# Will this change to a Trainium2 kernel pass its check?

The kernel runs 3 model parts in a row (pe, gru, lumina) on the 8 cores of one Trainium2 chip. It is written with Tile and Bass and kept as a source tree under src/, which a build step joins into one file. The check builds it, runs it in the instruction-level simulator with the race detector on, and compares the outputs with a reference. The source before the change passes.

## The change

~~~diff
--- a/src/pe/front.py
+++ b/src/pe/front.py
@@ -3,9 +3,9 @@
 from src.lumina import load as l_load
 from src.pe import attention, ln_a, load, proj, qkv
 from src.pe import config as c
-PE = """H12 T0 H2 c0 c1 T1 c2 c3 c4 c5 B K0 T2 Q0 T3 V0 T4 T5 K1 k0 T6 Q1 q0 T7 V1 k1 T8 q1 T9 K2 k2
+PE = """H12 T0 H3 T1 H2 B K0 T2 Q0 T3 V0 c0 c1 T4 c2 c3 c4 c5 T5 K1 k0 T6 Q1 q0 T7 V1 k1 T8 q1 T9 K2 k2
         P0 Q2 P1 V2 P2 V3 q2 P3 V4 P4 h1 P5 h1"""
-ACT = "D0 D1 T0 T1 W c0 c1 T2 c2 c3 B K0 T3 c4 c5 Q0 V0 T4 T5 K1 T6 Q1 T7 V1 T8 T9 K2 Q2 V2 V3 V4"
+ACT = "T0 W T1 B K0 T2 Q0 D0 T3 V0 c0 c1 D1 T4 c2 c3 c4 c5 T5 K1 T6 Q1 T7 V1 T8 T9 K2 Q2 V2 V3 V4"
 DVE = """S0 G0 S1 N0 G1 S2 N1 A W G2 S3 N2 G3 S4 N3 G4 S5 N4 G5 S6 N5 G6 S7 N6 G7 S8 N7 G8 S9 N8 G9 k0 q0 N9 k1 q1 k2
          M0 M1 M2 M3 q2 M4 M5"""
 UNIT = {"K": lambda g: 2 * g, "Q": lambda g: 2 * g + 1}
@@ -31,7 +31,7 @@
                 ln_a.biases(nc, a, t, s, stream, tk)
             elif op in "Hh":
                 s.vv.wait(nc.tensor, 5 if op == "h" else 0)
-                warm(nc, a, t, i, 6 if op == "h" else 1)
+                warm(nc, a, t, i, 6 if op == "h" else 7)
             elif op == "c":
                 qkv.table_block(nc, a, t, k, s, i)
             elif op == "P":
--- a/src/pe/load.py
+++ b/src/pe/load.py
@@ -4,14 +4,17 @@
 VECS = (("pe_g_m", 0, 8), ("pe_b_m", 8, 8), ("pe_b_up", 16, 32))
 BC = ("pe_ls_a", "pe_b_o", "pe_ls_m", "pe_b_down")
 def first(nc, t, ins, stream):
-    k = {}
-    act, sp = nc.scalar, nc.sync
+    k = {"w": [], "cs": []}
+    sp, pool = nc.sync, nc.gpsimd
     x = ins["pe_x"].rearrange("(n p) d -> p n d", p=128)
+    weights = {0: (1, "pe_w_k"), 1: (0, "pe_w_q"), 2: (2, "pe_w_v")}
     for i in range(c.TILES):
         k["x", i] = stream.load(sp, t["x"][:, i, :], x[:, i, :])
-    k["w"] = [stream.load(act, t["wraw"][:, m, :, :], ins[name].rearrange("(p j) n -> p j n", j=8)) for m, name in ((1, "pe_w_k"), (0, "pe_w_q"), (2, "pe_w_v"))]
-    k["cs"] = [x for j, name in enumerate(("pe_cos", "pe_sin")) for x in rope.load(stream, act, ins[name], t["csrow"], j, ((0, 4), (512, 4), (1024, 2)))]
-    pool = nc.gpsimd
+        if i in weights:
+            m, name = weights[i]
+            k["w"].append(stream.load(sp, t["wraw"][:, m, :, :], ins[name].rearrange("(p j) n -> p j n", j=8)))
+        if i in (3, 4):
+            k["cs"] += rope.load(stream, sp, ins[("pe_cos", "pe_sin")[i - 3]], t["csrow"], i - 3, ((0, 4), (512, 4), (1024, 2)))
     k["gb"] = [stream.load(pool, t["gb_a"][:, j, :], ins[name].rearrange("(p j) -> p j", j=8)) for j, name in enumerate(("pe_g_a", "pe_b_a"))]
     k["bqk"] = [stream.load(pool, t["bqk"][:, j : j + 1], ins[name].rearrange("(p o) -> p o", o=1)) for j, name in enumerate(("pe_b_q", "pe_b_k"))]
     k["bv"] = stream.load(pool, t["bvraw"][:, :], ins["pe_b_v"][:].partition_broadcast(1))
--- a/src/pe/qkv.py
+++ b/src/pe/qkv.py
@@ -22,18 +22,19 @@
 def table_block(nc, a, t, k, s, x):
     j, at, w, tile = block(x)
     s.cd.wait(nc.tensor, 2 * j + 2)
+    s.cs.wait(nc.tensor, x - 3)
+    s.vv.wait(nc.tensor, 1 if x == 2 else 0)
     for n in range(w):
-        last = rope.transpose(nc, t["csdup"], j, tile + n, w, n, k.ident, a.bank(2 + x, 128 * w))
+        last = rope.transpose(nc, t["csdup"], j, tile + n, w, n, k.ident, a.bank(4 + x % 4, 128 * w))
     s.ct.up(last)
 def store_block(nc, a, t, s, x):
     j, at, w, _ = block(x)
     s.ct.wait(nc.scalar, x + 1)
-    s.cs.up(nc.scalar.copy(t[("cosT", "sinT")[j]][:, at : at + 128 * w], a.bank(2 + x, 128 * w)))
+    s.cs.up(nc.scalar.copy(t[("cosT", "sinT")[j]][:, at : at + 128 * w], a.bank(4 + x % 4, 128 * w)))
 def project(nc, a, t, s, m):
     col, at, n, _ = unit(m)
     s.ws.wait(nc.tensor, 8)
     s.ht.wait(nc.tensor, (at + n) // 128)
-    s.cs.wait(nc.tensor, m % 2 + 1)
     s.qb.wait(nc.tensor, m - 1)
     ps = a.bank(2 + m % 2, n)
     for ch in range(c.K):
@@ -66,7 +67,7 @@
     s.ws.wait(nc.tensor, 8)
     s.ht.wait(nc.tensor, 2 * v + 2)
     s.be.wait(nc.tensor, 3)
-    s.cs.wait(nc.tensor, v % 2 + 5)
+    s.cs.wait(nc.tensor, 4 if v else 0)
     s.vv.wait(nc.tensor, v - 1)
     for i in range(2):
         ps = a.bank(6 + v % 2, 128, at=128 * i)
~~~

## Review

The diff reorders the PE and ACT op strings in src/pe/front.py, changes the warm argument from 1 to 7, and moves table banks to 4 + x % 4. This look reads lines 1-80 of src/pe/front.py: what does each letter do, and in what order do the engines run?

~~~text
$ cat -n src/pe/front.py | sed -n '1,80p'
1	from src.common.sems import sems
2	from src.common.warm import warm
3	from src.lumina import load as l_load
4	from src.pe import attention, ln_a, load, proj, qkv
5	from src.pe import config as c
6	PE = """H12 T0 H2 c0 c1 T1 c2 c3 c4 c5 B K0 T2 Q0 T3 V0 T4 T5 K1 k0 T6 Q1 q0 T7 V1 k1 T8 q1 T9 K2 k2
7	        P0 Q2 P1 V2 P2 V3 q2 P3 V4 P4 h1 P5 h1"""
8	ACT = "D0 D1 T0 T1 W c0 c1 T2 c2 c3 B K0 T3 c4 c5 Q0 V0 T4 T5 K1 T6 Q1 T7 V1 T8 T9 K2 Q2 V2 V3 V4"
9	DVE = """S0 G0 S1 N0 G1 S2 N1 A W G2 S3 N2 G3 S4 N3 G4 S5 N4 G5 S6 N5 G6 S7 N6 G7 S8 N7 G8 S9 N8 G9 k0 q0 N9 k1 q1 k2
10	         M0 M1 M2 M3 q2 M4 M5"""
11	UNIT = {"K": lambda g: 2 * g, "Q": lambda g: 2 * g + 1}
12	def steps(order):
13	    for step in order.split():
14	        yield step[0], int(step[1:] or 0)
15	def section(tc, a, t, k, ins, stream):
16	    nc = tc.nc
17	    s = sems(tc, "pf", "vt vec bm be ws st ag ve rs hr tr ht cd ct cs pj qb rt t1 qc ro fr pv vv s mx nm nt st2 ex po ln rc nd pp wo fin")
18	    done = {}
19	    a.used.clear()
20	    with tc.tile_critical(name="pe_front", done=done):
21	        tk = load.first(nc, t, ins, stream)
22	        nc.scalar.preload_act_table_set("natural_log_exp_and_others")
23	        tk |= load.second(nc, t, ins, stream, tk)
24	        for i in range(c.TILES):
25	            ln_a.rstd(nc, t, k, s, i)
26	        qkv.frame(nc, t, s)
27	        for op, i in steps(PE):
28	            if op == "T":
29	                ln_a.transpose(nc, a, t, k, s, i)
30	            elif op == "B":
31	                ln_a.biases(nc, a, t, s, stream, tk)
32	            elif op in "Hh":
33	                s.vv.wait(nc.tensor, 5 if op == "h" else 0)
34	                warm(nc, a, t, i, 6 if op == "h" else 1)
35	            elif op == "c":
36	                qkv.table_block(nc, a, t, k, s, i)
37	            elif op == "P":
38	                attention.score_pair(nc, a, t, s, i)
39	            elif op == "V":
40	                qkv.values(nc, a, t, s, i)
41	            elif op in "KQ":
42	                qkv.project(nc, a, t, s, UNIT[op](i))
43	            else:
44	                qkv.rotate(nc, a, t, k, s, UNIT[op.upper()](i))
45	        for op, i in steps(ACT):
46	            if op == "D":
47	                qkv.duplicate(nc, t, s, stream, tk, i)
48	            elif op == "W":
49	                ln_a.scale_weights(nc, t, s, stream, tk, nc.scalar, range(3))
50	            elif op == "T":
51	                ln_a.evacuate(nc, a, t, s, i)
52	            elif op == "B":
53	                ln_a.store_biases(nc, a, t, s, stream, tk)
54	            elif op == "c":
55	                qkv.store_block(nc, a, t, s, i)
56	            elif op == "V":
57	                qkv.store_values(nc, a, t, s, i)
58	            else:
59	                qkv.add_bias(nc, a, t, s, UNIT[op](i))
60	        for op, i in steps(DVE):
61	            if op == "S":
62	                ln_a.stats(nc, t, s, stream, tk, i)
63	            elif op == "G":
64	                ln_a.aggregate(nc, t, s, i)
65	            elif op == "N":
66	                ln_a.normalize(nc, t, s, i)
67	            elif op == "M":
68	                attention.max_pair(nc, a, t, s, i)
69	            elif op == "A":
70	                ln_a.gain(nc, t, s, stream, tk)
71	            elif op == "W":
72	                ln_a.scale_weights(nc, t, s, stream, tk, nc.vector, range(3, 8))
73	            else:
74	                qkv.combine(nc, a, t, s, UNIT[op.upper()](i))
75	        attention.programs(nc, a, t, k, s)
76	        s.vv.wait(nc.sync, 5)
77	        s.ro.wait(nc.sync, 12)
78	        tk["w_down"] = load.down(nc, t, ins, stream, 1)
79	        tk |= l_load.modulation(nc, t, ins, stream)
80	        proj.fold_scale(nc, t, s, stream, tk)
~~~

The file showed the emission loops: PE runs T, B, H, c, K, Q, V in string order, and rotate k0 on PE; ACT runs D, T, W, B, c, K, Q, V. This look follows the qkv.py hunks: which semaphores and banks do table_block, store_block, project, rotate, values and their ACT partners use?

~~~text
$ cat -n src/pe/qkv.py | sed -n '1,80p'
1	from concourse import mybir
2	from src.common import rope
3	from src.pe import config as c
4	AF = mybir.ActivationFunctionType
5	ALU = mybir.AluOpType
6	def unit(m):
7	    at, n = c.GROUPS[m // 2]
8	    return (0 if m % 2 else 1), at, n, ("QA", "QB") if m % 2 else ("KA", "KB")
9	def frame(nc, t, s):
10	    s.rs.wait(nc.gpsimd, c.TILES)
11	    jobs = [(name, slice(half, half + 64), 0.0) for name, half in (("QA", 64), ("QB", 0), ("KA", 64), ("KB", 0))]
12	    for name, rows, value in jobs + [("KA", slice(64, 65), 1.0), ("KB", slice(0, 1), 1.0)]:
13	        s.fr.wait(nc.gpsimd, s.fr.n)
14	        s.fr.up(nc.gpsimd.memset(t[name][rows, :], value))
15	def duplicate(nc, t, s, stream, tk, j):
16	    for ticket in tk["cs"][3 * j : 3 * j + 3]:
17	        stream.need(nc.scalar, ticket)
18	    for h in range(2):
19	        s.cd.up(rope.duplicate(nc, t["csrow"], t["csdup"], c.TILES, j, h))
20	def block(x):
21	    return x // 3, *((0, 4, 0), (512, 4, 4), (1024, 2, 8))[x % 3]
22	def table_block(nc, a, t, k, s, x):
23	    j, at, w, tile = block(x)
24	    s.cd.wait(nc.tensor, 2 * j + 2)
25	    for n in range(w):
26	        last = rope.transpose(nc, t["csdup"], j, tile + n, w, n, k.ident, a.bank(2 + x, 128 * w))
27	    s.ct.up(last)
28	def store_block(nc, a, t, s, x):
29	    j, at, w, _ = block(x)
30	    s.ct.wait(nc.scalar, x + 1)
31	    s.cs.up(nc.scalar.copy(t[("cosT", "sinT")[j]][:, at : at + 128 * w], a.bank(2 + x, 128 * w)))
32	def project(nc, a, t, s, m):
33	    col, at, n, _ = unit(m)
34	    s.ws.wait(nc.tensor, 8)
35	    s.ht.wait(nc.tensor, (at + n) // 128)
36	    s.cs.wait(nc.tensor, m % 2 + 1)
37	    s.qb.wait(nc.tensor, m - 1)
38	    ps = a.bank(2 + m % 2, n)
39	    for ch in range(c.K):
40	        last = nc.tensor.matmul(ps, lhsT=t["wqkv"][:, col, ch, :], rhs=t["hT"][:, ch, at : at + n], start=ch == 0, stop=ch == c.K - 1)
41	    s.pj.up(last)
42	def add_bias(nc, a, t, s, m):
43	    col, at, n, _ = unit(m)
44	    s.be.wait(nc.scalar, 2)
45	    s.pj.wait(nc.scalar, m + 1)
46	    s.qb.up(nc.scalar.activation(t["qk0"][:, col, at : at + n], a.bank(2 + m % 2, n), AF.Identity, bias=t["beff"][:, col : col + 1]))
47	def rotate(nc, a, t, k, s, m):
48	    col, at, n, _ = unit(m)
49	    s.qb.wait(nc.tensor, m + 1)
50	    s.cs.wait(nc.tensor, 6)
51	    s.t1.wait(nc.tensor, m - 1)
52	    s.rt.up(nc.tensor.matmul(a.bank(4 + m % 2, n), lhsT=k.rot, rhs=t["qk0"][:, col, at : at + n], start=True, stop=True))
53	def combine(nc, a, t, s, m):
54	    col, at, n, names = unit(m)
55	    cols = slice(at, at + n)
56	    q, tmp = t["qk0"][:, col, cols], t["rope_tmp"][:, m % 2, 0:n]
57	    s.cs.wait(nc.vector, 6)
58	    s.rt.wait(nc.vector, m + 1)
59	    s.t1.up(nc.vector.tensor_tensor(out=tmp, in0=a.bank(4 + m % 2, n), in1=t["sinT"][:, cols], op=ALU.mult))
60	    s.qc.up(nc.vector.tensor_tensor(out=q, in0=q, in1=t["cosT"][:, cols], op=ALU.mult))
61	    s.qc.wait(nc.vector, m + 1)
62	    for h, name in enumerate(names):
63	        rows = slice(64 * h, 64 * h + 64)
64	        s.ro.up(nc.vector.tensor_tensor(out=t[name][rows, cols], in0=q[rows], in1=tmp[rows], op=ALU.add))
65	def values(nc, a, t, s, v):
66	    s.ws.wait(nc.tensor, 8)
67	    s.ht.wait(nc.tensor, 2 * v + 2)
68	    s.be.wait(nc.tensor, 3)
69	    s.cs.wait(nc.tensor, v % 2 + 5)
70	    s.vv.wait(nc.tensor, v - 1)
71	    for i in range(2):
72	        ps = a.bank(6 + v % 2, 128, at=128 * i)
73	        for ch in range(c.K):
74	            nc.tensor.matmul(ps, lhsT=t["hT"][:, ch, 128 * (2 * v + i) : 128 * (2 * v + i) + 128], rhs=t["wqkv"][:, 2, ch, :], start=ch == 0, stop=False)
75	        last = nc.tensor.matmul(ps, lhsT=t["ones"][0:1, :], rhs=t["bvrow"][:, :], start=False, stop=True)
76	    s.pv.up(last)
77	def store_values(nc, a, t, s, v):
78	    s.pv.wait(nc.scalar, v + 1)
79	    out = t["V"][:, 2 * v : 2 * v + 2, :].rearrange("p n (x d) -> p n x d", x=3)[:, :, 0::2, :]
80	    s.vv.up(nc.scalar.copy(out, a.bank(6 + v % 2, 256).rearrange("p (n x d) -> p n x d", n=2, x=2)))
~~~

Table blocks now land in banks 4 to 7: c0 and c4 in 4, c1 and c5 in 5, c2 in 6, c3 in 7, where rotate (line 52) uses 4 and 5 and values (line 72) uses 6 and 7. Open: reuse of banks 4-7, the moved loads, csdup timing, warm length. This look opens src/pe/ln_a.py, reached from the T, B and W ops: which banks and semaphores do they use?

~~~text
$ cat -n src/pe/ln_a.py | sed -n '1,80p'
1	from concourse import mybir
2	from src.common import norm
3	from src.pe import config as c
4	AF = mybir.ActivationFunctionType
5	ALU = mybir.AluOpType
6	def gain(nc, t, s, stream, tk):
7	    stream.need(nc.vector, tk["gb"][0])
8	    s.vec.up(nc.vector.tensor_copy(t["gain"][:, :], t["gb_a"][:, 0, :]))
9	def biases(nc, a, t, s, stream, tk):
10	    pe = nc.tensor
11	    for ticket in [tk["gb"][1]] + tk["w"] + [tk["bv"]]:
12	        stream.need(pe, ticket)
13	    s.ht.wait(pe, 2)
14	    b_a = t["gb_a"][:, 1, :]
15	    for m in range(2):
16	        for ch in range(c.K):
17	            pe.matmul(a.bank(1, 1, at=m), lhsT=t["wraw"][:, m, ch, :], rhs=b_a[:, ch : ch + 1], start=ch == 0, stop=ch == c.K - 1)
18	    row = a.bank(1, 128, rows=slice(0, 1), at=64)
19	    for ch in range(c.K):
20	        pe.matmul(row, lhsT=b_a[:, ch : ch + 1], rhs=t["wraw"][:, 2, ch, :], start=ch == 0, stop=False)
21	    s.bm.up(pe.matmul(row, lhsT=t["ones"][0:1, 0:1], rhs=t["bvraw"][:, :], start=False, stop=True))
22	def store_biases(nc, a, t, s, stream, tk):
23	    for ticket in tk["bqk"]:
24	        stream.need(nc.scalar, ticket)
25	    s.bm.wait(nc.scalar, 1)
26	    for m in range(2):
27	        s.be.up(nc.scalar.activation(t["beff"][:, m : m + 1], a.bank(1, 1, at=m), AF.Identity, bias=t["bqk"][:, m : m + 1]))
28	    s.be.up(nc.scalar.copy(t["bvrow"][:, :], a.bank(1, 128, rows=slice(0, 1), at=64)))
29	def scale_weights(nc, t, s, stream, tk, eng, chunks):
30	    s.vec.wait(eng, 1)
31	    for ticket in tk["w"]:
32	        stream.need(eng, ticket)
33	    for ch in chunks:
34	        out, w, g = t["wqkv"][:, :, ch, :], t["wraw"][:, :, ch, :], t["gain"][:, ch : ch + 1]
35	        if eng is nc.scalar:
36	            s.ws.up(eng.activation(out, w, AF.Copy, scale=g))
37	        else:
38	            s.ws.up(eng.tensor_scalar(out, w, g, None, ALU.mult))
39	def stats(nc, t, s, stream, tk, i):
40	    stream.need(nc.vector, tk["x", i])
41	    raw = t["raw"][:, i % 2, :]
42	    for j in range(2):
43	        s.st.up(nc.vector.bn_stats(out=raw[:, 6 * j : 6 * j + 6], in_=t["x"][:, i, 512 * j : 512 * j + 512]))
44	def aggregate(nc, t, s, i):
45	    s.st.wait(nc.vector, 2 * i + 2)
46	    s.ag.up(nc.vector.bn_aggr(out=t["mv"][:, i, :], in_=t["raw"][:, i % 2, :]))
47	def rstd(nc, t, k, s, i):
48	    s.ag.wait(nc.gpsimd, i + 1)
49	    s.rs.up(norm.rstd(nc, t["mv"][:, i, 1:2], t["rs"][:, i : i + 1], k.mhalf[:, 0:1], c.EPS, s.ve))
50	def normalize(nc, t, s, i):
51	    s.rs.wait(nc.vector, i + 1)
52	    s.tr.wait(nc.vector, i - 2)
53	    s.hr.up(norm.normalize(nc, t[f"hrow{i % 3}"][:, :], t["x"][:, i, :], t["mv"][:, i, 0:1], t["rs"][:, i : i + 1]))
54	def transpose(nc, a, t, k, s, i):
55	    s.hr.wait(nc.tensor, i + 1)
56	    s.ht.wait(nc.tensor, i - 1)
57	    s.be.wait(nc.tensor, 3 if i == 3 else 0)
58	    ps, h = a.bank_bf(i % 2), t[f"hrow{i % 3}"]
59	    for ch in range(c.K):
60	        last = nc.tensor.transpose(ps[:, 128 * ch : 128 * ch + 128], h[:, ch :: c.K], k.ident)
61	    s.tr.up(last)
62	def evacuate(nc, a, t, s, i):
63	    s.tr.wait(nc.scalar, i + 1)
64	    ps = a.bank_bf(i % 2).rearrange("p (c r) -> p c r", c=c.K)
65	    s.ht.up(nc.scalar.copy(t["hT"][:, :, 128 * i : 128 * i + 128], ps))
~~~

ln_a.py shows T on banks 0 and 1 guarded by ht (line 56) and be (line 57), and B on bank 1 guarded by ht 2; these do not touch banks 4 to 7. The diff changes the last argument of warm in front.py from 1 to 7: where is warm defined, and what does that argument select?

~~~text
$ grep -rnE 'warm\(|def bank|bank_bf|used' src
src/pe/front.py:19:    a.used.clear()
src/pe/front.py:34:                warm(nc, a, t, i, 6 if op == "h" else 1)
src/pe/ln_m.py:11:    s.vt.up(nc.tensor.transpose(a.bank_bf(3, 48, at=64), t["vrow"][:, :], k.ident[0:48, 0:48]))
src/pe/ln_m.py:14:    s.vec.up(nc.scalar.copy(t["vec"][:, :], a.bank_bf(3, 48, at=64)))
src/pe/ln_m.py:52:            ps = a.bank_bf(4 + ch // 5, 96, at=128 * (ch % 5))
src/pe/ln_m.py:60:            last = nc.tensor.transpose(a.bank_bf(3 - j // 2, 128, at=128 * (j % 2)), h[:, 128 * j : 128 * j + 128], k.ident)
src/pe/ln_m.py:75:            scale(nc, t, s, eng, ch, t["h2T"][:, ch, 0:96], a.bank_bf(4 + ch // 5, 96, at=128 * (ch % 5)))
src/pe/ln_m.py:80:                scale(nc, t, s, eng, 4 * f + j, t["h2T"][:, 4 * f + j, 96:160], a.bank_bf(3 - j // 2, 64, at=128 * (j % 2) + 64 * f))
src/pe/ln_a.py:58:    ps, h = a.bank_bf(i % 2), t[f"hrow{i % 3}"]
src/pe/ln_a.py:64:    ps = a.bank_bf(i % 2).rearrange("p (c r) -> p c r", c=c.K)
src/pe/attention.py:42:            last = nc.tensor.transpose(a.bank_bf(u % 3, 128, rows=row, at=128 * i), t["nmx"][:, tile(b, i), h : h + 1], k.ident)
src/pe/attention.py:50:        last = nc.vector.tensor_copy(t["Q" + x][row, BLOCKS[b] : BLOCKS[b] + Q], a.bank_bf(u % 3, 256, rows=row))
src/pe/back.py:8:    a.used.clear()
src/gru/drive.py:4:    ps = a.bank_bf(0, 768)
src/gru/drive.py:14:    ps = a.bank_bf(3, 192)
src/common/warm.py:1:def warm(nc, a, t, n, bank=7, times=4):
src/common/arena.py:9:    def __init__(self, used):
src/common/arena.py:11:        self.used = used
src/common/arena.py:13:        self.used.add(name)
src/common/arena.py:22:        self.used = set()
src/common/arena.py:23:        self.t = Tensors(self.used)
src/common/arena.py:34:    def bank(self, i, cols=BANK, rows=slice(0, 128), at=0):
src/common/arena.py:37:        self.used.add(i // 2)
src/common/arena.py:39:    def bank_bf(self, i, cols=2 * BANK, rows=slice(0, 128), at=0):
src/common/arena.py:48:        names = [n for n in self.used if n not in but]
src/lumina/mod.py:10:    s.ct.up(pe.transpose(a.bank_bf(2, 12), t["lvrow"][:, :], k.ident[0:12, 0:12]))
src/lumina/mod.py:19:    s.cs.up(nc.scalar.activation(t["condb"][:, :], a.bank_bf(2, 12), AF.Silu))
src/lumina/fold.py:6:    ps = a.bank_bf(5, 4)
src/lumina/ln.py:18:    ps = a.bank_bf(1, 192)
src/lumina/ln.py:25:    ps = a.bank_bf(1, 384)
src/lumina/attention.py:13:        ps = a.bank_bf(2, 256)
~~~

The grep placed warm in src/common/warm.py line 1, with default bank 7, and a.bank in src/common/arena.py lines 34-39. The argument changed in the diff is thus the PSUM bank. What does warm write and read there, with what waits?

~~~text
$ cat -n src/common/warm.py | sed -n '1,12p'
1	def warm(nc, a, t, n, bank=7, times=4):
2	    ones = t["ones"][:, :].unsqueeze(1).broadcast_to([128, times, 128])
3	    for _ in range(n):
4	        last = nc.tensor.matmul(a.bank(bank, 128 * times).rearrange("p (n c) -> p n c", n=times), lhsT=t["ones"][:, :], rhs=ones, start=True, stop=True)
5	    return last
~~~

The grep placed the bank helpers in src/common/arena.py at lines 34 and 39, used by the table blocks, warm and values of the diff. How is a bank placed in PSUM, and how are SBUF tiles such as csrow and csdup handed out?

~~~text
$ cat -n src/common/arena.py | sed -n '1,60p'
1	from concourse import mybir
2	BF = mybir.dt.bfloat16
3	F32 = mybir.dt.float32
4	SIZE = {BF: 2, F32: 4}
5	REGIONS = {"A": (0, 65536), "B": (65536, 65536), "C": (131072, 16384), "D": (147456, 65344)}
6	TOTAL = 212800
7	BANK = 512
8	class Tensors(dict):
9	    def __init__(self, used):
10	        super().__init__()
11	        self.used = used
12	    def __getitem__(self, name):
13	        self.used.add(name)
14	        return super().__getitem__(name)
15	class Arena:
16	    def __init__(self, nc):
17	        self.nc = nc
18	        base = -(-nc.sbuf_base // 32) * 32
19	        self.slab = nc.alloc_sbuf_tensor("arena_slab", [128, TOTAL], mybir.dt.uint8)
20	        self.base = base
21	        self.pairs = [nc.alloc_psum_tensor(f"banks{2 * i}{2 * i + 1}", [128, 2 * BANK], F32) for i in range(4)]
22	        self.used = set()
23	        self.t = Tensors(self.used)
24	    def place(self, plan):
25	        for name, (region, offset, shape, dtype) in plan.items():
26	            start, room = REGIONS[region]
27	            size = SIZE[dtype]
28	            for n in shape[1:]:
29	                size *= n
30	            assert offset % 32 == 0 and offset + size <= room, (name, offset, size, room)
31	            assert name not in self.t, name
32	            self.t[name] = self.nc.alloc_sbuf_tensor_at(name, list(shape), dtype, offset=self.base + start + offset)
33	        return self.t
34	    def bank(self, i, cols=BANK, rows=slice(0, 128), at=0):
35	        start = BANK * (i % 2) + at
36	        assert start + cols <= 2 * BANK
37	        self.used.add(i // 2)
38	        return self.pairs[i // 2][rows, start : start + cols]
39	    def bank_bf(self, i, cols=2 * BANK, rows=slice(0, 128), at=0):
40	        return self.bank(i, cols // 2, rows, at // 2).bitcast(BF)
41	    def whole(self, *names):
42	        out = []
43	        for n in names:
44	            x = self.pairs[n] if isinstance(n, int) else dict.__getitem__(self.t, n)
45	            out.append(x[tuple(slice(None) for _ in x.shape)])
46	        return out
47	    def touched(self, *but):
48	        names = [n for n in self.used if n not in but]
49	        return self.whole(*sorted(names, key=str))
~~~

warm writes 512 columns of its bank from ones with no ACT reader; the five warm matmuls after T0 land in bank 7, and store_block c3 reads that bank only after later PE work. D0 and D1 now run late on ACT: where are csrow and csdup placed, what lies beside them, and what is GROUPS?

~~~text
$ grep -rnE 'csrow|csdup|GROUPS =|"(wraw|cosT|sinT|qk0|rope_tmp|hT|wqkv|hrow|x|gb_a|raw|QA|KA|V)"|hrow' src/pe
src/pe/config.py:9:GROUPS = ((0, 256), (256, 512), (768, 512))
src/pe/front.py:39:            elif op == "V":
src/pe/front.py:56:            elif op == "V":
src/pe/plan.py:3:    "x": ("A", 0, (128, 10, 1024), BF),
src/pe/plan.py:4:    "hT": ("A", 20480, (128, 8, 1280), BF),
src/pe/plan.py:5:    "wraw": ("A", 40960, (128, 3, 8, 128), BF),
src/pe/plan.py:6:    "wqkv": ("A", 47104, (128, 3, 8, 128), BF),
src/pe/plan.py:7:    "hrow0": ("A", 53248, (128, 1024), BF),
src/pe/plan.py:8:    "hrow1": ("A", 55296, (128, 1024), BF),
src/pe/plan.py:9:    "hrow2": ("D", 30720, (128, 1024), BF),
src/pe/plan.py:10:    "qk0": ("A", 57344, (128, 2, 1280), BF),
src/pe/plan.py:11:    "csrow": ("A", 62464, (128, 2, 10, 32), BF),
src/pe/plan.py:15:    "csdup": ("D", 19456, (128, 2, 10, 128), BF),
src/pe/plan.py:19:    "gb_a": ("D", 3424, (128, 2, 8), BF),
src/pe/plan.py:23:    "raw": ("D", 3680, (128, 2, 12), F32),
src/pe/plan.py:26:    "cosT": ("D", 4096, (128, 1280), BF),
src/pe/plan.py:27:    "sinT": ("D", 6656, (128, 1280), BF),
src/pe/plan.py:28:    "QA": ("D", 9216, (128, 1280), BF),
src/pe/plan.py:30:    "KA": ("D", 28160, (128, 1280), BF),
src/pe/plan.py:32:    "V": ("D", 14336, (128, 10, 192), BF),
src/pe/plan.py:35:    "rope_tmp": ("D", 32768, (128, 2, 512), BF),
src/pe/ln_m.py:21:    raw = t["raw"][0 : OWN[own], SLOT[own] - 10, 6 * n : 6 * n + 6]
src/pe/ln_m.py:26:    s.ag.up(nc.vector.bn_aggr(out=mv(t, own), in_=t["raw"][0 : OWN[own], SLOT[own] - 10, 0 : 6 * parts]))
src/pe/ln_a.py:8:    s.vec.up(nc.vector.tensor_copy(t["gain"][:, :], t["gb_a"][:, 0, :]))
src/pe/ln_a.py:14:    b_a = t["gb_a"][:, 1, :]
src/pe/ln_a.py:17:            pe.matmul(a.bank(1, 1, at=m), lhsT=t["wraw"][:, m, ch, :], rhs=b_a[:, ch : ch + 1], start=ch == 0, stop=ch == c.K - 1)
src/pe/ln_a.py:20:        pe.matmul(row, lhsT=b_a[:, ch : ch + 1], rhs=t["wraw"][:, 2, ch, :], start=ch == 0, stop=False)
src/pe/ln_a.py:34:        out, w, g = t["wqkv"][:, :, ch, :], t["wraw"][:, :, ch, :], t["gain"][:, ch : ch + 1]
src/pe/ln_a.py:40:    stream.need(nc.vector, tk["x", i])
src/pe/ln_a.py:41:    raw = t["raw"][:, i % 2, :]
src/pe/ln_a.py:43:        s.st.up(nc.vector.bn_stats(out=raw[:, 6 * j : 6 * j + 6], in_=t["x"][:, i, 512 * j : 512 * j + 512]))
src/pe/ln_a.py:46:    s.ag.up(nc.vector.bn_aggr(out=t["mv"][:, i, :], in_=t["raw"][:, i % 2, :]))
src/pe/ln_a.py:53:    s.hr.up(norm.normalize(nc, t[f"hrow{i % 3}"][:, :], t["x"][:, i, :], t["mv"][:, i, 0:1], t["rs"][:, i : i + 1]))
src/pe/ln_a.py:58:    ps, h = a.bank_bf(i % 2), t[f"hrow{i % 3}"]
src/pe/ln_a.py:65:    s.ht.up(nc.scalar.copy(t["hT"][:, :, 128 * i : 128 * i + 128], ps))
src/pe/attention.py:79:            last = nc.tensor.matmul(a.bank(3, Q, at=Q * h), lhsT=t["V"][:, j, 64 * h : 64 * h + 128], rhs=t["PT"][:, n % 3, 512 * h + Q * kt : 512 * h + Q * kt + Q],
src/pe/load.py:11:        k["x", i] = stream.load(sp, t["x"][:, i, :], x[:, i, :])
src/pe/load.py:12:    k["w"] = [stream.load(act, t["wraw"][:, m, :, :], ins[name].rearrange("(p j) n -> p j n", j=8)) for m, name in ((1, "pe_w_k"), (0, "pe_w_q"), (2, "pe_w_v"))]
src/pe/load.py:13:    k["cs"] = [x for j, name in enumerate(("pe_cos", "pe_sin")) for x in rope.load(stream, act, ins[name], t["csrow"], j, ((0, 4), (512, 4), (1024, 2)))]
src/pe/load.py:15:    k["gb"] = [stream.load(pool, t["gb_a"][:, j, :], ins[name].rearrange("(p j) -> p j", j=8)) for j, name in enumerate(("pe_g_a", "pe_b_a"))]
(54 lines in all)
~~~

The grep gave csrow at A 62464, csdup at D 19456, and GROUPS of 256, 512 and 512 columns, so K0 and Q0 need ht 2 only. csdup, of 2*10*128*2 = 5120 bytes, ends at D 24576; which tiles of src/pe/plan.py lie between those offsets, and do csrow's bytes meet another tile?

~~~text
$ cat -n src/pe/plan.py | sed -n '1,60p'
1	from src.common.arena import BF, F32
2	PLAN = {
3	    "x": ("A", 0, (128, 10, 1024), BF),
4	    "hT": ("A", 20480, (128, 8, 1280), BF),
5	    "wraw": ("A", 40960, (128, 3, 8, 128), BF),
6	    "wqkv": ("A", 47104, (128, 3, 8, 128), BF),
7	    "hrow0": ("A", 53248, (128, 1024), BF),
8	    "hrow1": ("A", 55296, (128, 1024), BF),
9	    "hrow2": ("D", 30720, (128, 1024), BF),
10	    "qk0": ("A", 57344, (128, 2, 1280), BF),
11	    "csrow": ("A", 62464, (128, 2, 10, 32), BF),
12	    "w_down": ("A", 0, (128, 32, 1024), BF),
13	    "w_up": ("B", 0, (128, 8, 4096), BF),
14	    "w_o": ("C", 0, (128, 8, 1024), BF),
15	    "csdup": ("D", 19456, (128, 2, 10, 128), BF),
16	    "vec": ("D", 3136, (128, 48), F32),
17	    "gain": ("D", 3328, (128, 8), F32),
18	    "bqk": ("D", 3872, (128, 2), BF),
19	    "gb_a": ("D", 3424, (128, 2, 8), BF),
20	    "mv": ("D", 3456, (128, 16, 2), F32),
21	    "rs": ("D", 3584, (128, 16), F32),
22	    "beff": ("D", 3648, (128, 4), F32),
23	    "raw": ("D", 3680, (128, 2, 12), F32),
24	    "mx": ("D", 3776, (128, 2, 2, 3), F32),
25	    "tiny": ("D", 3840, (128, 4), F32),
26	    "cosT": ("D", 4096, (128, 1280), BF),
27	    "sinT": ("D", 6656, (128, 1280), BF),
28	    "QA": ("D", 9216, (128, 1280), BF),
29	    "QB": ("D", 11776, (128, 1280), BF),
30	    "KA": ("D", 28160, (128, 1280), BF),
31	    "KB": ("D", 61440, (128, 1280), BF),
32	    "V": ("D", 14336, (128, 10, 192), BF),
33	    "bvrow": ("D", 18176, (1, 128), BF),
34	    "bvraw": ("D", 18432, (1, 128), BF),
35	    "rope_tmp": ("D", 32768, (128, 2, 512), BF),
36	    "PT": ("D", 19456, (128, 3, 1024), BF),
37	    "nmx": ("D", 25600, (128, 10, 2), BF),
38	    "rc": ("D", 30720, (128, 2, 256), F32),
39	    "send_g": ("D", 34816, (128, 8, 96), BF),
40	    "send_e": ("D", 36352, (128, 8, 64), BF),
41	    "recv_g": ("D", 37376, (128, 8, 96), BF),
42	    "recv_e": ("D", 38912, (128, 8, 64), BF),
43	    "xo_g": ("D", 39936, (96, 1024), BF),
44	    "xo_e": ("D", 41984, (128, 512), BF),
45	    "bc_g": ("D", 43008, (128, 4, 1024), BF),
46	    "bc_e": ("D", 51200, (128, 4, 512), BF),
47	    "xb_g": ("D", 55296, (96, 1024), F32),
48	    "xb_e": ("D", 59392, (128, 512), F32),
49	    "h2T": ("D", 61440, (128, 8, 160), BF),
50	    "ones": ("D", 64000, (128, 128), BF),
51	    "vrow": ("D", 64256, (48, 128), BF),
52	    "hid": ("D", 4096, (128, 32, 160), BF),
53	    "bb_g": ("D", 19456, (96, 1024), F32),
54	    "bb_e": ("D", 23552, (128, 512), F32),
55	    "h2_g": ("D", 25600, (96, 1024), BF),
56	    "h2_e": ("D", 27648, (128, 512), BF),
57	    "y_g": ("D", 28672, (96, 1024), BF),
58	    "y_e": ("D", 30720, (128, 512), BF),
59	}
~~~

The plan lines printed earlier for csrow, csdup, wraw and x give their offsets; the loads that fill csrow, wraw and x are now all issued on sp in src/pe/load.py, while duplicate fills csdup from csrow (qkv.py:19). Which loads follow on sp, act and pool in second, and do any of them wait on a semaphore or reuse those tiles?

~~~text
$ cat -n src/pe/load.py | sed -n '1,60p'
1	from concourse import bass
2	from src.common import rope
3	from src.pe import config as c
4	VECS = (("pe_g_m", 0, 8), ("pe_b_m", 8, 8), ("pe_b_up", 16, 32))
5	BC = ("pe_ls_a", "pe_b_o", "pe_ls_m", "pe_b_down")
6	def first(nc, t, ins, stream):
7	    k = {}
8	    act, sp = nc.scalar, nc.sync
9	    x = ins["pe_x"].rearrange("(n p) d -> p n d", p=128)
10	    for i in range(c.TILES):
11	        k["x", i] = stream.load(sp, t["x"][:, i, :], x[:, i, :])
12	    k["w"] = [stream.load(act, t["wraw"][:, m, :, :], ins[name].rearrange("(p j) n -> p j n", j=8)) for m, name in ((1, "pe_w_k"), (0, "pe_w_q"), (2, "pe_w_v"))]
13	    k["cs"] = [x for j, name in enumerate(("pe_cos", "pe_sin")) for x in rope.load(stream, act, ins[name], t["csrow"], j, ((0, 4), (512, 4), (1024, 2)))]
14	    pool = nc.gpsimd
15	    k["gb"] = [stream.load(pool, t["gb_a"][:, j, :], ins[name].rearrange("(p j) -> p j", j=8)) for j, name in enumerate(("pe_g_a", "pe_b_a"))]
16	    k["bqk"] = [stream.load(pool, t["bqk"][:, j : j + 1], ins[name].rearrange("(p o) -> p o", o=1)) for j, name in enumerate(("pe_b_q", "pe_b_k"))]
17	    k["bv"] = stream.load(pool, t["bvraw"][:, :], ins["pe_b_v"][:].partition_broadcast(1))
18	    return k
19	def own_rows(nc, t, ins, pid):
20	    g = ins["pe_x"][c.FIRST :, :].rearrange("(t s) d -> t s d", t=c.STEPS)
21	    for s in range(c.STEPS):
22	        nc.sync.dma_start(out=t["xo_g"][16 * s : 16 * s + 16, :], in_=g[s, bass.ds(pid * 16, 16), :])
23	    for n in range(2):
24	        nc.sync.dma_start(out=t["xo_e"][64 * n : 64 * n + 64, :], in_=ins["pe_x"][bass.ds(pid * 64, 64), 512 * n : 512 * n + 512])
25	def second(nc, t, ins, stream, tk):
26	    k = {}
27	    for ticket in tk["w"] + tk["cs"] + tk["gb"] + tk["bqk"] + [tk["bv"]]:
28	        stream.need(nc.sync, ticket)
29	    k["vec"] = [stream.load(nc.sync, t["vrow"][row : row + n, :], ins[name].rearrange("(c p) -> c p", p=128)) for name, row, n in VECS]
30	    k["bc"] = [stream.load(nc.sync, t["bc_g"][:, j, :], ins[name][:].partition_broadcast(128)) for j, name in enumerate(BC)]
31	    k["bc_e"] = []
32	    for n in range(2):
33	        for ticket in k["bc"]:
34	            stream.need(nc.sync, ticket)
35	        k["bc_e"].append(stream.load(nc.sync, t["bc_e"][64 * n : 64 * n + 64, :, :], t["bc_g"][64 * n : 64 * n + 64, :, 512 * n : 512 * n + 512]))
36	    w_o, w_up = (ins[n].rearrange("(c p) n -> p c n", p=128) for n in ("pe_w_o", "pe_w_up"))
37	    k["w_o"] = [stream.load(nc.sync, t["w_o"][:, 4 * m : 4 * m + 4, :], w_o[:, 4 * m : 4 * m + 4, :]) for m in range(2)]
38	    k["w_up"] = [stream.load(nc.sync, t["w_up"][:, m, :], w_up[:, m, :]) for m in range(8)]
39	    return k
40	def down(nc, t, ins, stream, part):
41	    w = ins["pe_w_down"].rearrange("(c p) n -> p c n", p=128)
42	    return [stream.load(nc.sync, t["w_down"][:, 4 * m : 4 * m + 4, :], w[:, 4 * m : 4 * m + 4, :]) for m in range(4 * part, 4 * part + 4)]
~~~

plan.py gives csdup 5120 bytes from D 19456, shared with PT, and csrow inside w_down; second makes sp need the w and cs tickets before its own loads. Still open: whether 19 loads in a row on sp block, and how tickets are counted. Where are stream, its load and need, and the semaphore wait defined?

~~~text
$ grep -rnE 'class |def (load|need|wait|up|sems|__init__|duplicate|transpose)\b|Stream\(|queue|def first|dma_start' src/common
src/common/arena.py:8:class Tensors(dict):
src/common/arena.py:9:    def __init__(self, used):
src/common/arena.py:15:class Arena:
src/common/arena.py:16:    def __init__(self, nc):
src/common/stream.py:2:class Stream:
src/common/stream.py:3:    def __init__(self, tc):
src/common/stream.py:7:    def load(self, queue, out, in_):
src/common/stream.py:8:        key = str(queue.engine)
src/common/stream.py:14:            queue.wait_ge(sem, 16 * turn)
src/common/stream.py:15:        queue.dma_start(out=out, in_=in_).then_inc(sem, 16)
src/common/stream.py:18:    def need(self, engine, ticket):
src/common/consts.py:14:class Consts:
src/common/consts.py:15:    def __init__(self, tc, arena):
src/common/rope.py:3:def load(stream, queue, source, csrow, j, blocks):
src/common/rope.py:7:        tickets.append(stream.load(queue, csrow[:, j, tile : tile + w, :], src))
src/common/rope.py:10:def duplicate(nc, csrow, out, n, j, h):
src/common/rope.py:13:def transpose(nc, dup, j, tile, w, n, ident, ps):
src/common/sems.py:1:class Sem:
src/common/sems.py:2:    def __init__(self, tc, name):
src/common/sems.py:6:    def up(self, inst, by=1):
src/common/sems.py:10:    def wait(self, engine, value):
src/common/sems.py:15:def sems(tc, prefix, names):
~~~

The grep pointed to src/common/stream.py lines 2-18, where load makes its queue wait for 16 * turn before dma_start. All 19 loads now use sp, so turn decides. How are semaphores chosen and turned over, and what does need wait for?

~~~text
$ cat -n src/common/stream.py | sed -n '1,40p'
1	DEPTH = 12
2	class Stream:
3	    def __init__(self, tc):
4	        self.tc = tc
5	        self.rings = {}
6	        self.seen = {}
7	    def load(self, queue, out, in_):
8	        key = str(queue.engine)
9	        if key not in self.rings:
10	            self.rings[key] = [0, [self.tc.alloc_semaphore(f"load_{key.split('.')[-1]}_{i}") for i in range(DEPTH)]]
11	        ring = self.rings[key]
12	        turn, sem = ring[0] // DEPTH, ring[1][ring[0] % DEPTH]
13	        if turn:
14	            queue.wait_ge(sem, 16 * turn)
15	        queue.dma_start(out=out, in_=in_).then_inc(sem, 16)
16	        ring[0] += 1
17	        return sem, 16 * (turn + 1)
18	    def need(self, engine, ticket):
19	        sem, value = ticket
20	        key = (str(engine.engine), sem.num)
21	        if value > self.seen.get(key, 0):
22	            engine.wait_ge(sem, value)
23	            self.seen[key] = value
~~~

The same grep pointed to src/common/rope.py lines 3-13 for the load, duplicate and transpose used by the table hunks. Which bytes of csrow does each load fill, which does duplicate read, and how does transpose write its bank?

~~~text
$ cat -n src/common/rope.py | sed -n '1,30p'
1	from concourse import mybir
2	ALU = mybir.AluOpType
3	def load(stream, queue, source, csrow, j, blocks):
4	    tickets, tile = [], 0
5	    for at, w in blocks:
6	        src = source[at : at + 128 * w, :].rearrange("(p n) d -> p n d", n=w)
7	        tickets.append(stream.load(queue, csrow[:, j, tile : tile + w, :], src))
8	        tile += w
9	    return tickets
10	def duplicate(nc, csrow, out, n, j, h):
11	    dst = out[:, j, :, 64 * h : 64 * h + 64].rearrange("p n (i two) -> p n i two", two=2)
12	    return nc.scalar.copy(dst, csrow[:, j, :, :].unsqueeze(3).broadcast_to([128, n, 32, 2]))
13	def transpose(nc, dup, j, tile, w, n, ident, ps):
14	    return nc.tensor.matmul(ps[:, n :: w] if w > 1 else ps, lhsT=dup[:, j, tile, :], rhs=ident, start=True, stop=True, skip_group_check=True)
~~~

stream.py showed turn = position // 12 and a queue wait before each reuse; rope.py showed that each duplicate call reads one table (index j) of csrow, and that each transpose is one matmul with start and stop set. sp reuses rings only after the earlier load, and no hazard was found. src/common/sems.py and attention.py's writer of PT stay unread. Does the full check agree with the bank and order analysis?

## Verdict

1. The change puts the weight and table loads on sp, issues c0 to c5 after V0, moves tables from banks 2-7 to 4-7 and early warm from bank 1 to 7.
2. Banks 2 and 3: project's removed cs wait guarded table blocks there; none land there now.
3. Banks 4 and 5: c4 waits cs 1 and c5 cs 2, the stores of c0 and c1. rotate waits cs 6 (qkv.py:50).
4. Bank 6: V0 precedes c2, which waits vv 1. V2 waits cs 4 and vv 1. Bank 7: warm and c3 are both PE work in order; V1 waits cs 4, the store of c3.
5. Bank 1: H2 after T1 would have overwritten T1's unread result, but bank 7 avoids this. B waits ht 2 and T3 be 3 (ln_a.py:13, 57).
6. Loads: 10 + 3 + 6 = 19 on a ring of 12. stream.py:13-14 waits for the slot's first load before reuse; no such load waits on a later one. Ticket order suits duplicate.
7. Engine order: ACT D0 precedes c0, and D1 follows c1 but precedes T4; PE c3 waits cd 4 after T4, whose ht 3 comes from ACT T2. No cycle appears.
8. csdup shares bytes with PT; PT's writer was not read, but likely depends on scores, which PE issues after c5. csrow is covered by w_down part 1, gated by vv 5 and ro 12. sems.py is unread; a negative wait is likely empty, as qb m - 1 was.
9. The greatest risk, bank reuse in 4 to 7, comes out guarded.

Forecast: passes.

## The check

~~~text
tile_stack_pe_gru_lumina.py: 40 modules, 1534 lines
Relative error of output 0 in the simulator: 3.135e-03
Relative error of output 1 in the simulator: 4.352e-03
Relative error of output 2 in the simulator: 4.836e-03
1 passed
~~~

## What the pass rests on

The check answered the question: the changed kernel passed, with relative errors of 3.135e-03, 4.352e-03 and 4.836e-03. For c2 the cs count is -1, so vv 1 alone in table_block names V0's store. The earlier grep pointed to Sem in src/common/sems.py lines 1-15, left unread: what does wait emit for a value of 0 or below?

~~~text
$ cat -n src/common/sems.py | sed -n '1,20p'
1	class Sem:
2	    def __init__(self, tc, name):
3	        self.sem = tc.alloc_semaphore(name)
4	        self.n = 0
5	        self.seen = {}
6	    def up(self, inst, by=1):
7	        inst.then_inc(self.sem, by)
8	        self.n += by
9	        return self.n
10	    def wait(self, engine, value):
11	        key = str(engine.engine)
12	        if value > self.seen.get(key, 0):
13	            engine.wait_ge(self.sem, value)
14	            self.seen[key] = value
15	def sems(tc, prefix, names):
16	    space = type("Sems", (), {})()
17	    for name in names.split():
18	        setattr(space, name, Sem(tc, f"{prefix}_{name}"))
19	    return space
~~~

sems.py lines 11-14 emit a wait only when the value exceeds the engine's recorded one, recorded from 0, so a value of 0 or below emits nothing. That closes the negative counts, such as cs -1 for c2. Does the run fail on bank 6 when vv 1 before c2 is taken away?

The wait for vv 1 in table_block orders c2's matmuls into bank 6 after ACT's store_values of V0, which reads that bank. Without it, c2 waits at most for cd 2, set by D0, which ACT runs before V0; T4 just ahead on PE waits for ht 3, set by ACT's T2, also before V0; and cs -1 emits nothing. D1, which c3 needs through cd 4, comes too late for c2. PE can thus overwrite V0's values while ACT reads them, which the race detector should report.

~~~diff
--- a/src/pe/qkv.py
+++ b/src/pe/qkv.py
@@ -23,7 +23,7 @@
     j, at, w, tile = block(x)
     s.cd.wait(nc.tensor, 2 * j + 2)
     s.cs.wait(nc.tensor, x - 3)
-    s.vv.wait(nc.tensor, 1 if x == 2 else 0)
+    s.vv.wait(nc.tensor, 0)
     for n in range(w):
         last = rope.transpose(nc, t["csdup"], j, tile + n, w, n, k.ident, a.bank(4 + x % 4, 128 * w))
     s.ct.up(last)
~~~

Data race: the race detector should stop the run with a RaceCondition on PSUM bank 6, between the c2 table matmul on PE and the ACT copy of V0 in store_values, qkv.py line 81 or nearby.

~~~text
tile_stack_pe_gru_lumina.py: 40 modules, 1534 lines
E   concourse.bass_interp.WorkerRaceCondition: Worker process crashed during simulation: 1 (exit code 1), 2 (exit code 1), 3 (exit code 1), 4 (exit code 1), 5 (exit code 1), 6 (exit code 1), 7 (exit code 1), 8 (exit code 1)
E   Worker 1 raised bass_rust.PsumBankConflict: PSUM bank conflict (core 0): PE WRITE(banks67) and the earlier Activation READ(banks67) both use PSUM bank 6, partitions 0-31, and nothing orders them: the earlier instruction is Activation instruction #15 and engine PE is only synchronized with Activation instructions through #13. Two engines may not access one 2048-byte PSUM bank within the same 32-partition quadrant at the same time, reads included and whether or not their bytes overlap (here partitions 0-127 on Activation and 0-127 on PE): the bank is one single-ported RAM per partition and the hardware does not arbitrate. On trn2 the NEFF runs to completion and NRT reports TRAINIUM_NC_ERROR_TYPE_PSUM_COLLISION (NRT_EXEC_COMPLETED_WITH_ERR, code 1004), a colliding read can return corrupted data and a colliding Activation or DVE write is mostly dropped; measured for every pairing of a PE write, an Activation read or write and a DVE read or write in one block, clean across quadrants and across banks. Order the two with a semaphore wait, or put them on different banks. (neuron-cc's sch
E   Prior Instruction I-696 : ACT TensorCopy wait:S[DVE_88]>=3 out=[dt.bfloat16@timed_kernel/V_137_set:[[1920, 128], [192, 2], [128, 2], [1, 64]]] in=[dt.float32@banks67_set:[[1024, 128], [1, 256]]]  update:S[pf_vv]++1 layer=timed_kernel
E   Current Instruction I-454 :  PE Matmult out=[dt.float32@banks67_set:[[1024, 128], [2, 128]]] in=[dt.bfloat16@timed_kernel/cst_96_set:[[640, 128], [1, 128]], dt.bfloat16@timed_kernel/csdup_120_set+1024:[[2560, 128], [1, 128]]] start_tensor_calc=True stop_tensor_calc=True tile_size=(128, 128) tile_position=(0, 0)  layer=timed_kernel
E   Prior READ AP: PhysicalAccessPattern(ap=[[1024, 128], [1, 256]], offset=0, dtype=dt.float32, dynamic_ap_info=None, memref='banks67', memsetref='banks67_set', shape_register=None, bass_ap=None)
E   Current WRITE AP: PhysicalAccessPattern(ap=[[1024, 128], [2, 128]], offset=0, dtype=dt.float32, dynamic_ap_info=None, memref='banks67', memsetref='banks67_set', shape_register=None, bass_ap=None)
E   Prior Instruction Traceback:
E     File "test_sim_stack_pe_gru_lumina.py", line 1161, in test_tile_stack_pe_gru_lumina
E       _rtest()
E     File "test_sim_stack_pe_gru_lumina.py", line 867, in test_tile_stack_pe_gru_lumina
E       _ret = tile_stack_pe_gru_lumina_kernel(tc, ins, outs)
E     File "src/main.py:8, in tile_stack_pe_gru_lumina_kernel
E       schedule__run(tc, ins, outs)
E     File "src/schedule.py:32, in schedule__run
E       tk = pe_front__section(tc, a, t, k, ins, stream)
E     File "src/pe/front.py:57, in pe_front__section
E       pe_qkv__store_values(nc, a, t, s, i)
E     File "src/pe/qkv.py:81, in pe_qkv__store_values
E       s.vv.up(nc.scalar.copy(out, a.bank(6 + v % 2, 256).rearrange("p (n x d) -> p n x d", n=2, x=2)))
E   Current Instruction Traceback:
E     File "test_sim_stack_pe_gru_lumina.py", line 1161, in test_tile_stack_pe_gru_lumina
E       _rtest()
E     File "test_sim_stack_pe_gru_lumina.py", line 867, in test_tile_stack_pe_gru_lumina
E       _ret = tile_stack_pe_gru_lumina_kernel(tc, ins, outs)
E     File "src/main.py:8, in tile_stack_pe_gru_lumina_kernel
E       schedule__run(tc, ins, outs)
E     File "src/schedule.py:32, in schedule__run
E       tk = pe_front__section(tc, a, t, k, ins, stream)
E     File "src/pe/front.py:36, in pe_front__section
E       pe_qkv__table_block(nc, a, t, k, s, i)
E     File "src/pe/qkv.py:28, in pe_qkv__table_block
E       last = common_rope__transpose(nc, t["csdup"], j, tile + n, w, n, k.ident, a.bank(4 + x % 4, 128 * w))
E     File "src/common/rope.py:14, in common_rope__transpose
E       return nc.tensor.matmul(ps[:, n :: w] if w > 1 else ps, lhsT=dup[:, j, tile, :], rhs=ident, start=True, stop=True, skip_group_check=True)
E   (The other workers' errors are in this exception's `raised`, and on stderr.)
1 failed
~~~

## Why

On PE, the changed op string in src/pe/front.py puts table block c2 after V0, and in src/pe/qkv.py both use PSUM bank 6. The ACT copy in store_values reads V0's values and raises vv; table_block makes PE wait for vv 1 before c2. The changed kernel passed. With that wait alone taken away, worker 1 raised PsumBankConflict on bank 6: PE was synchronized with Activation instructions only through #13, and the copy is #15. The runs do not isolate the cs waits, warm's move to bank 7 or the loads moved to sp.

In these runs, reuse of bank 6 between table blocks and values held where PE had waited for at least the count raised by the ACT copy of the earlier contents, and failed where c2 lacked that wait.

Read before the verdict: src/pe/front.py:1-80, src/pe/qkv.py:1-80, src/pe/ln_a.py:1-80, src/common/warm.py:1-12, src/common/arena.py:1-60, src/pe/plan.py:1-60, src/pe/load.py:1-60, src/common/stream.py:1-40, src/common/rope.py:1-30.
